# Will this change to a Trainium2 kernel pass its check?

The kernel runs 3 model parts in a row (gemma, jetmoe, whisper) on the 8 cores of one Trainium2 chip. It is written with Tile and Bass and kept as a source tree under src/, which a build step joins into one file. The check builds it, runs it in the instruction-level simulator with the race detector on, and compares the outputs with a reference. The source before the change passes.

## The change

~~~diff
--- a/src/gemma/ffn.py
+++ b/src/gemma/ffn.py
@@ -4,7 +4,6 @@
 from src.common.rows import moving
 from src.gemma.config import D, FT, KT, TOK
 CHUNK = 384
-HALF = D // 2
 def to_rows(k, innerT, weight, i, send, columns):
     for n in range(columns.start, columns.stop, CHUNK):
         ps = k.acc([128, CHUNK])
--- a/src/gemma/front.py
+++ b/src/gemma/front.py
@@ -31,15 +31,16 @@
     nc, ins = k.nc, k.ins
     rows = k.place("vec_rows", [128, 128], BF16)
     nc.vector.memset(rows[:], 0.0)
-    for name, at, n in (("gemma_g_a", 0, 18), ("gemma_g_m", 18, 18), ("jetmoe_g_m", 36, 16)):
-        nc.scalar.dma_start(out=rows[at : at + n, :], in_=ins[name].rearrange("(k p) -> k p", p=128))
+    for name, at, n in (("gemma_g_a", 0, 18), ("gemma_g_m", 18, 18), ("jetmoe_g_m", 36, 16), ("whisper_b_ck", 54, 2)):
+        nc.scalar.dma_start(out=rows[at : at + n, :], in_=ins[name][0 : n * 128].rearrange("(k p) -> k p", p=128))
+    nc.scalar.dma_start(out=rows[56:57, 0:64], in_=ins["whisper_b_ck"][256:320].rearrange("(o d) -> o d", o=1))
     return rows
 def columns(k, rows):
     nc = k.nc
-    ps = k.tr([128, 54])
-    nc.tensor.transpose(ps[:], rows[0:54, :], k.consts.ident[0:54, 0:54])
-    cols = k.place("vec_cols", [128, 54], F32)
+    ps = k.tr([128, 57])
+    nc.tensor.transpose(ps[:], rows[0:57, :], k.consts.ident[0:57, 0:57])
+    cols = k.place("vec_cols", [128, 57], F32)
     nc.vector.tensor_scalar_add(cols[:, 0:36], ps[:, 0:36], 1.0)
-    nc.vector.tensor_copy(cols[:, 36:54], ps[:, 36:54])
+    nc.vector.tensor_copy(cols[:, 36:57], ps[:, 36:57])
     return cols
 
--- a/src/gemma/layer.py
+++ b/src/gemma/layer.py
@@ -2,7 +2,6 @@
 from src.common.order import Event
 from src.gemma import attention, ffn, front, qkv, stages
 from src.gemma.config import BLOCKS, D, FT, KT, TT
-from src.gemma.ffn import HALF
 SCATTERED, GATHERED = 9000, 9000
 class Gemma:
     def __init__(self, k):
@@ -12,8 +11,7 @@
         self.v = k.place("g_v", [128, TT, 256], BF16)
         self.mixT = k.place("g_mixT", [128, 2, 512], BF16)
         self.hid = k.place("g_hid", [128, FT, 512], BF16)
-        self.send = [k.place("send", [128, D], BF16, at=4608 * (i % 2)) for i in range(4)]
-        self.send2 = [k.place("send", [128, HALF], BF16, at=2304 * (i % 4)) for i in range(8)]
+        self.send = [k.place("send", [128, D], BF16, at=4608 * (i % 2)) for i in range(8)]
         self.recv = [k.place("recv", [128, D], BF16, at=4608 * (i % 4)) for i in range(8)]
         self.hT = k.place("g_hT", [128, TT, 8, 288], BF16)
         self.ready = [Event() for _ in range(TT)]
@@ -29,11 +27,12 @@
         self.front.load(3)
         self.front.room()
         self.wo = s.load("g_o", [128, 2, D], BF16, k.ins["gemma_w_o"].rearrange("(k p) d -> p k d", p=128))
-        self.gains = front.gains(k)
-        self.tabs = qkv.tables(k, self.front.rs)
-        self.mask = attention.mask(k)
+    def load_vectors(self):
+        self.gains = front.gains(self.k)
+        self.tabs = qkv.tables(self.k, self.front.rs)
     def prepare(self):
         self.cols = front.columns(self.k, self.gains)
+        self.mask = attention.mask(self.k)
     def load_ffn(self):
         self.blocks, self.down = ffn.load_hidden(self.k), ffn.load_down(self.k)
     def attend(self, round1):
@@ -88,16 +87,9 @@
         yield from ffn.hidden(*args, range(3, FT), range(0, 4), self.hid)
     def outer(self, round2, after):
         k = self.k
-        first = []
-        for half in range(2):
-            cut = range(half * HALF, (half + 1) * HALF)
-            for i in range(TT):
-                send, recv = self.send2[4 * half + i], self.recv[4 + i]
-                yield from ffn.to_rows(k, self.hid, self.down, i, send, cut)
-                landed = round2.scatter(recv[:, cut.start : cut.stop], send[:])
-                if half:
-                    both = [first[i], landed]
-                    k.line.spawn(after(i, lambda both=both: [w() for w in both], recv), rank=1, delay=SCATTERED)
-                else:
-                    first.append(landed)
+        for i in range(TT):
+            send, recv = self.send[4 + i], self.recv[4 + i]
+            yield from ffn.to_rows(k, self.hid, self.down, i, send, range(D))
+            landed = round2.scatter(recv[:], send[:])
+            k.line.spawn(after(i, landed, recv), rank=1, delay=SCATTERED)
 
--- a/src/jetmoe/layer.py
+++ b/src/jetmoe/layer.py
@@ -15,7 +15,7 @@
         self.y1 = k.place("g_own", [PARTS, TT, WIDTH], BF16)
         self.ready = [Event() for _ in range(TT)]
         self.finished = [Event() for _ in range(TT)]
-        self.shared = [Event() for _ in range(TT)]
+        self.shared = Event()
     @property
     def gain(self):
         return self.gemma.cols[:, 36:54]
@@ -39,13 +39,18 @@
             yield 100, GATHERED
             arrived()
             k.line.fire(self.ready[i], 0)
-            k.line.spawn(self.share(i), rank=8)
         return stage
-    def share(self, i):
-        if i:
-            yield self.shared[i - 1]
-        yield from shared.tile(self.k, self.h_all, i, self.gain, self.w, self.hsT)
-        self.k.line.fire(self.shared[i], 0)
+    def share(self):
+        k, hs = self.k, None
+        for i in range(TT):
+            yield self.ready[i]
+            hT = yield from shared.turned(k, self.h_all, i, self.gain)
+            if hs is not None:
+                yield from shared.back(k, hs, i - 1, self.hsT)
+            hs = yield from shared.product(k, hT, i, self.w)
+        yield 0, 800
+        yield from shared.back(k, hs, TT - 1, self.hsT)
+        k.line.fire(self.shared, 0)
     def main(self, round3, sent):
         k = self.k
         hgT = k.place("m_hgT", [128, KT, CAP], BF16)
@@ -54,7 +59,7 @@
         y = [k.place("m_y", [128, D], BF16, at=4096 * m) for m in range(2)]
         yield self.ready[TT - 1]
         yield from dispatch.taken(k, self.h_all, self.slots, self.gain, hgT)
-        yield self.shared[TT - 1]
+        yield self.shared
         yield from experts.hidden(k, hgT, self.blocks, hid)
         yield from experts.shrink(k, hid, self.down, yT, y)
         exchange = round3()
--- a/src/jetmoe/shared.py
+++ b/src/jetmoe/shared.py
@@ -8,25 +8,29 @@
     return k.stream.load("s_gu", [128, KT, 2, SHARED], BF16, *w)
 def load_down(k):
     return [k.stream.load("s_sd", [n, D], BF16, k.ins["jetmoe_w_sd"][at : at + n, :]) for at, n in SHARED_TILES]
-def tile(k, h_all, i, gain, w, hsT):
-    nc = k.nc
+def turned(k, h_all, i, gain):
     hT = k.place("m_hT", [128, KT, 128], BF16, at=4096 * (i % 2))
     for a in range(0, KT, 8):
         ps = k.tr([128, 8, 128])
         for j in range(8):
-            nc.tensor.transpose(ps[:, j, :], h_all[:, i, (a + j) * 128 : (a + j + 1) * 128], k.consts.ident[:])
-        nc.vector.tensor_tensor(hT[:, a : a + 8, :], ps[:], gain[:, a : a + 8].unsqueeze(2).broadcast_to([128, 8, 128]), ALU.mult)
-        yield mm(8, 128), 600
+            k.nc.tensor.transpose(ps[:, j, :], h_all[:, i, (a + j) * 128 : (a + j + 1) * 128], k.consts.ident[:])
+        k.nc.vector.tensor_tensor(hT[:, a : a + 8, :], ps[:], gain[:, a : a + 8].unsqueeze(2).broadcast_to([128, 8, 128]), ALU.mult)
+        yield mm(8, 128)
+    return hT
+def product(k, hT, i, w):
+    nc = k.nc
     ps = k.acc([128, 2, SHARED])
     k.matmuls(ps[:].rearrange("p n f -> p (n f)"), ((hT[:, kt, :], w[:, kt].rearrange("p n f -> p (n f)")) for kt in range(KT)))
     t = k.place("m_silu", [128, SHARED], F32, at=704 * (i % 2))
     nc.scalar.activation(t[:], ps[:, 0, :], ACT.Silu)
     hs = k.place("m_hs", [128, SHARED], BF16, at=352 * (i % 2))
     nc.vector.tensor_tensor(hs[:], t[:], ps[:, 1, :], ALU.mult)
-    yield mm(KT, 2 * SHARED), 1500
+    yield mm(KT, 2 * SHARED)
+    return hs
+def back(k, hs, i, hsT):
     ps = k.tr([128, 2, 128])
     for m, (at, n) in enumerate(SHARED_TILES):
-        nc.tensor.transpose(ps[0:n, m, :], hs[:, at : at + n], k.consts.ident[:])
+        k.nc.tensor.transpose(ps[0:n, m, :], hs[:, at : at + n], k.consts.ident[:])
         k.evac(hsT[m][0:n, i * 128 : (i + 1) * 128], ps[0:n, m, :])
     yield 150
 
--- a/src/plan.py
+++ b/src/plan.py
@@ -1,7 +1,7 @@
 from src.common.arena import KB, SBUF_BYTES
 CONSTS = (
     ("c_ramp", 1024), ("c_row", 32), ("c_ident", 256), ("c_ident32", 512), ("c_fold", 480), ("c_fold0", 480), ("c_fold1", 480),
-    ("c_same", 512), ("vec_cols", 256), ("w_cols", 384), ("w_bv", 640), ("w_bias", 2304),
+    ("c_same", 512), ("vec_cols", 256), ("w_rows", 256), ("w_cols", 384), ("w_bv", 640), ("w_bias", 2304),
 )
 ROWS = (
     ("g_own", 3072), ("g_x1", 6144), ("g_y0", 3072), ("g_gain", 1536), ("g_row", 256), ("g_h", 1536), ("g_shard", 1152), ("row_junk", 768), ("row_sum", 1536),
@@ -36,7 +36,7 @@
     for region in regions:
         at = max(stack(s, at, items) for items in region)
     s["c_mask"] = (s["m_hsT0"][0], 1536)
-    s["vec_rows"], s["w_rows"] = (s["send"][0], 256), (s["send"][0] + 256, 256)
+    s["vec_rows"] = (s["send"][0], 256)
     s["m_hT"], s["m_yT"] = (s["m_y"][0], 8192), (s["m_hgT"][0], 5120)
     s["g_junk"] = (s["g_rot"][0], 4608)
     s["ring"] = (at, (SBUF_BYTES - at) // 64 * 64)
--- a/src/schedule.py
+++ b/src/schedule.py
@@ -12,8 +12,8 @@
 E = mybir.EngineType
 def collected(k, exchange, mine, every, out):
     columns = out.shape[1]
+    k.nc.scalar.copy(every[0:PARTS, 0], mine[0:PARTS])
     exchange.to_first(every[0:PARTS], mine[0:PARTS])
-    k.nc.gpsimd.tensor_copy(every[0:PARTS, 0], mine[0:PARTS])
     for b in range(BLOCKS):
         w = min(WIDTH, columns - b * WIDTH)
         for i in range(4):
@@ -25,11 +25,12 @@
         k = Kernel(tc, stack, sbuf_map(), ins, outs)
         k.line = Timeline()
         gemma, whisper = Gemma(k), Whisper(k)
-        whisper.load_vectors()
+        gemma.load_vectors()
+        whisper.memory.load()
+        gemma.load()
         gemma.rows.load()
         slots = Slots(k)
-        whisper.memory.load()
-        gemma.load()
+        whisper.load_vectors()
         gemma.load_ffn()
         moe = JetMoe(k, gemma)
         moe.load()
@@ -38,14 +39,15 @@
         rounds = k.exchange
         def main():
             yield from whisper.memory.turn()
-            whisper.prepare()
-            yield from whisper.remember()
             gemma.prepare()
+            yield from whisper.remember(gemma.cols[:, 54:57])
             yield from gemma.attend(rounds.open([*gemma.recv[0:4], gemma.hT], 8))
             slots.make(k)
             moe.slots = slots
+            whisper.prepare()
             yield from gemma.inner()
-            second = rounds.open([*gemma.recv[4:8], moe.h_all], 12)
+            second = rounds.open([*gemma.recv[4:8], moe.h_all], 8)
+            k.line.spawn(moe.share(), rank=8)
             yield from gemma.outer(second, moe.take_over(second))
             third = lambda: rounds.open([*moe.recv, whisper.h_all[0], every], 6)
             yield from moe.main(third, lambda: k.line.spawn(collected(k, rounds.current, gemma.rows.y0, every, outs[0]), rank=4))
--- a/src/whisper/layer.py
+++ b/src/whisper/layer.py
@@ -22,8 +22,8 @@
         self.raw, self.bias = vectors.load(self.k), vectors.over_rows(self.k)
     def prepare(self):
         self.cols = vectors.columns(self.k, *self.raw)
-    def remember(self):
-        yield from self.memory.keys(self.cols)
+    def remember(self, bias):
+        yield from self.memory.keys(bias)
         yield from self.memory.values()
         self.k.line.fire(self.remembered, 0)
     def gathered(self, exchange, n, x, st, gain, bias):
--- a/src/whisper/memory.py
+++ b/src/whisper/memory.py
@@ -22,13 +22,13 @@
                 k.nc.tensor.transpose(ps[:, j, :], self.mem[:, j, kt * 128 : kt * 128 + 128], k.consts.ident[:])
             k.evac(self.memT[:, kt, :], ps[:].rearrange("p j t -> p (j t)"))
             yield mm(RT, 128)
-    def keys(self, cols):
+    def keys(self, bias):
         k = self.k
         for m, (at, n) in enumerate(TILES):
             for c in range(0, FRAMES, 384):
                 ps = k.acc([128, 384])
                 k.matmuls(ps[0:n, :], ((self.w[0][:, kt, at : at + n], self.memT[:, kt, c : c + 384]) for kt in range(KT)))
-                k.nc.vector.tensor_scalar(self.kT[0:n, m, c : c + 384], ps[0:n, :], cols["b_ck"][0:n, m : m + 1], None, ALU.add)
+                k.nc.vector.tensor_scalar(self.kT[0:n, m, c : c + 384], ps[0:n, :], bias[0:n, m : m + 1], None, ALU.add)
                 yield mm(KT, 384)
     def values(self):
         k = self.k
--- a/src/whisper/vectors.py
+++ b/src/whisper/vectors.py
@@ -1,7 +1,7 @@
 from src.common.arena import BF16, F32
 from src.common.rows import spread
 from src.whisper.config import BLOCKS, D, HIDDEN, MINE, PARTS, WIDTH
-COLUMNS = [(f"b_{n}", MINE) for n in ("q", "k", "v", "cq", "ck", "cv")] + [("b_up", HIDDEN)]
+COLUMNS = [(f"b_{n}", MINE) for n in ("q", "k", "v", "cq")] + [("b_up", HIDDEN)]
 COLUMNS += [(f"{a}_{b}", D) for b in "acm" for a in "gb"]
 def load(k):
     nc = k.nc
@@ -11,9 +11,9 @@
     for name, n in COLUMNS:
         src = k.ins[f"whisper_{name}"]
         full = n // 128
-        nc.scalar.dma_start(out=rows[at : at + full, :], in_=src[0 : full * 128].rearrange("(k p) -> k p", p=128))
+        nc.gpsimd.dma_start(out=rows[at : at + full, :], in_=src[0 : full * 128].rearrange("(k p) -> k p", p=128))
         if n % 128:
-            nc.scalar.dma_start(out=rows[at + full : at + full + 1, 0 : n % 128], in_=src[full * 128 : n].rearrange("(o d) -> o d", o=1))
+            nc.gpsimd.dma_start(out=rows[at + full : at + full + 1, 0 : n % 128], in_=src[full * 128 : n].rearrange("(o d) -> o d", o=1))
             full += 1
         where[name] = (at, at + full)
         at += full
~~~

## Review

The diff moves w_rows out of the send region and leaves vec_rows alone at the start of send, while send itself changes its rotation. This look reads src/plan.py, where both are placed. Which regions hold send, m_hsT0, c_mask, m_y and g_rot, and which names stack over the same bytes?

~~~text
$ cat -n src/plan.py | sed -n '1,60p'
1	from src.common.arena import KB, SBUF_BYTES
2	CONSTS = (
3	    ("c_ramp", 1024), ("c_row", 32), ("c_ident", 256), ("c_ident32", 512), ("c_fold", 480), ("c_fold0", 480), ("c_fold1", 480),
4	    ("c_same", 512), ("vec_cols", 256), ("w_cols", 384), ("w_bv", 640), ("w_bias", 2304),
5	)
6	ROWS = (
7	    ("g_own", 3072), ("g_x1", 6144), ("g_y0", 3072), ("g_gain", 1536), ("g_row", 256), ("g_h", 1536), ("g_shard", 1152), ("row_junk", 768), ("row_sum", 1536),
8	    ("g_stat", 32),
9	)
10	SLOTS = (("m_small", 512), ("m_pick", 1280), ("m_back0", 1024), ("m_back1", 1024), ("m_hsT0", 1024), ("m_hsT1", 1024))
11	ATTENTION = (
12	    ("g_qT", 2048), ("g_kT", 2048), ("g_v", 2048), ("g_mixT", 2048), ("cosT", 2048), ("sinT", 2048), ("cos_in", 1024), ("sin_in", 1024),
13	    ("g_rot", 4096), ("g_th", 3072), ("g_p", 3072), ("g_pT", 1536), ("g_cs", 1024), ("g_soft", 128),
14	)
15	FFN = (("g_hid", 9216), ("g_gelu", 4096), ("gap", 8320), ("m_tri", 512), ("m_scaled", 1280), ("m_hs", 704), ("m_silu", 1408))
16	EXPERT = (("m_hgT", 5120), ("m_hidT", 7040), ("m_y", 8192), ("m_act", 1280))
17	WHISPER = (
18	    ("w_x", 1536), ("w_hT", 1920), ("w_qT", 576), ("w_kT", 576), ("w_v", 640), ("w_sc", 1920), ("w_p", 3072), ("w_pT", 2304), ("w_mix", 640),
19	    ("w_mixT", 576), ("w_part", 2560), ("w_hid", 960), ("w_small", 512), ("w_st", 64), ("w_tail", 192), ("w_mask", 384),
20	)
21	TRAFFIC = (("w_h", 3 * 3072), ("w_recv", 3 * 2560), ("w_every", 512))
22	def stack(spans, base, items):
23	    for name, size in items:
24	        spans[name] = (base, size)
25	        base += (size + 31) // 32 * 32
26	    return base
27	def sbuf_map():
28	    s = {}
29	    at = 0
30	    for items in (CONSTS, ROWS, SLOTS, (("w_ckT", 4608), ("w_cv", 3840), ("send", 9216), ("recv", 18432))):
31	        at = stack(s, at, items)
32	    regions = (
33	        ((("g_hT", 18432),), (("m_h_all", 18432),), TRAFFIC),
34	        (ATTENTION, FFN, EXPERT, WHISPER, (("c_tmp", 1024), ("c_tmp2", 32), ("g_junk", 4608))),
35	    )
36	    for region in regions:
37	        at = max(stack(s, at, items) for items in region)
38	    s["c_mask"] = (s["m_hsT0"][0], 1536)
39	    s["vec_rows"], s["w_rows"] = (s["send"][0], 256), (s["send"][0] + 256, 256)
40	    s["m_hT"], s["m_yT"] = (s["m_y"][0], 8192), (s["m_hgT"][0], 5120)
41	    s["g_junk"] = (s["g_rot"][0], 4608)
42	    s["ring"] = (at, (SBUF_BYTES - at) // 64 * 64)
43	    return s
~~~

The map puts send just after w_cv, vec_rows at the start of send, c_mask over m_hsT0 and m_hsT1, and m_hT over m_y. The diff also alters the count given to rounds.open, the copy beside to_first, the stage inside take_over, the Event shared and the load calls. Where in src/ are those helpers and the tiles defined and used?

~~~text
$ grep -rnE 'def (open|place|to_first|scatter|gather|spawn|fire|tr|acc|evac|take_over|load|load_vectors|over_rows|room|shard|mask|tables|load_hidden|load_down|current)\b|class |send2|HALF|w_rows|vec_rows|c_mask' src
src/jetmoe/gates.py:4:class Slots:
src/jetmoe/experts.py:5:def load(k):
src/jetmoe/layer.py:8:class JetMoe:
src/jetmoe/layer.py:22:    def load(self):
src/jetmoe/layer.py:28:    def take_over(self, round2):
src/jetmoe/shared.py:5:def load(k):
src/jetmoe/shared.py:9:def load_down(k):
src/whisper/selfattn.py:6:def load(k):
src/whisper/selfattn.py:13:def mask(k):
src/whisper/cross.py:6:def load(k):
src/whisper/layer.py:7:class Whisper:
src/whisper/layer.py:16:    def load(self):
src/whisper/layer.py:21:    def load_vectors(self):
src/whisper/vectors.py:6:def load(k):
src/whisper/vectors.py:8:    rows = k.place("w_rows", [128, 128], BF16)
src/whisper/vectors.py:28:def over_rows(k):
src/whisper/memory.py:5:class Memory:
src/whisper/memory.py:11:    def load(self):
src/whisper/ffn.py:4:def load(k):
src/gemma/stages.py:4:class Rows:
src/gemma/stages.py:14:    def load(self):
src/gemma/layer.py:5:from src.gemma.ffn import HALF
src/gemma/layer.py:7:class Gemma:
src/gemma/layer.py:16:        self.send2 = [k.place("send", [128, HALF], BF16, at=2304 * (i % 4)) for i in range(8)]
src/gemma/layer.py:21:    def load(self):
src/gemma/layer.py:93:            cut = range(half * HALF, (half + 1) * HALF)
src/gemma/layer.py:95:                send, recv = self.send2[4 * half + i], self.recv[4 + i]
src/gemma/front.py:6:class Front:
src/gemma/front.py:12:    def load(self, i):
src/gemma/front.py:14:    def room(self):
src/gemma/front.py:32:    rows = k.place("vec_rows", [128, 128], BF16)
src/gemma/attention.py:5:def mask(k):
src/gemma/attention.py:7:    m = k.place("c_mask", [128, 384], F32)
src/gemma/ffn.py:7:HALF = D // 2
src/gemma/ffn.py:14:def load_hidden(k):
src/gemma/ffn.py:23:def load_down(k):
src/gemma/qkv.py:5:def tables(k, rs):
src/common/arena.py:11:class Arena:
src/common/arena.py:18:    def place(self, name, shape, dtype, at=0):
src/common/stream.py:2:class Stream:
(65 lines in all)
~~~

The grep points to src/gemma/layer.py for send, recv, load and outer, but the exchange and timeline helpers fell past the shown lines. This look reads src/gemma/layer.py from the diff. Which sends and receives surround outer, where do gains, tables, mask and the front loads stand, and when do tiles on send come into being?

~~~text
$ cat -n src/gemma/layer.py | sed -n '1,80p'
1	from src.common.arena import BF16
2	from src.common.order import Event
3	from src.gemma import attention, ffn, front, qkv, stages
4	from src.gemma.config import BLOCKS, D, FT, KT, TT
5	from src.gemma.ffn import HALF
6	SCATTERED, GATHERED = 9000, 9000
7	class Gemma:
8	    def __init__(self, k):
9	        self.k = k
10	        self.front, self.rows = front.Front(k), stages.Rows(k)
11	        self.qT, self.kT = (k.place(n, [128, 2, 512], BF16) for n in ("g_qT", "g_kT"))
12	        self.v = k.place("g_v", [128, TT, 256], BF16)
13	        self.mixT = k.place("g_mixT", [128, 2, 512], BF16)
14	        self.hid = k.place("g_hid", [128, FT, 512], BF16)
15	        self.send = [k.place("send", [128, D], BF16, at=4608 * (i % 2)) for i in range(4)]
16	        self.send2 = [k.place("send", [128, HALF], BF16, at=2304 * (i % 4)) for i in range(8)]
17	        self.recv = [k.place("recv", [128, D], BF16, at=4608 * (i % 4)) for i in range(8)]
18	        self.hT = k.place("g_hT", [128, TT, 8, 288], BF16)
19	        self.ready = [Event() for _ in range(TT)]
20	        self.done = [Event() for _ in range(TT)]
21	    def load(self):
22	        k, s = self.k, self.k.stream
23	        w = lambda n: s.load(f"g_{n}", [128, KT, 256], BF16, k.ins[f"gemma_w_{n}"].rearrange("(k p) f -> p k f", p=128))
24	        self.front.load(0)
25	        self.wv = w("v")
26	        self.front.load(1)
27	        self.wk, self.wq = w("k"), w("q")
28	        self.front.load(2)
29	        self.front.load(3)
30	        self.front.room()
31	        self.wo = s.load("g_o", [128, 2, D], BF16, k.ins["gemma_w_o"].rearrange("(k p) d -> p k d", p=128))
32	        self.gains = front.gains(k)
33	        self.tabs = qkv.tables(k, self.front.rs)
34	        self.mask = attention.mask(k)
35	    def prepare(self):
36	        self.cols = front.columns(self.k, self.gains)
37	    def load_ffn(self):
38	        self.blocks, self.down = ffn.load_hidden(self.k), ffn.load_down(self.k)
39	    def attend(self, round1):
40	        k, f = self.k, self.front
41	        p = {}
42	        def tile(i):
43	            f.stats(i)
44	            yield from f.transpose(i, self.cols)
45	            yield from qkv.values(k, self.wv, f.xT[i // 2], i, self.v)
46	            qkv.table(k, self.tabs, f.rs, i)
47	            yield 500
48	        def group(g):
49	            for w, out in ((self.wk, self.kT), (self.wq, self.qT)):
50	                yield from qkv.rotated(k, w, f.xT[g], self.tabs, g, out)
51	        def rows_out(i):
52	            attention.mix(k, p[i], self.v, f.rs, i, self.mixT)
53	            yield 1000
54	            yield from ffn.to_rows(k, self.mixT, lambda f, n: self.wo[:, f, n : n + ffn.CHUNK], i, self.send[i], range(D))
55	            landed = round1.scatter(self.recv[i][:], self.send[i][:])
56	            k.line.spawn(self.middle(i, landed, round1), rank=1, delay=SCATTERED)
57	        yield from tile(0)
58	        yield from tile(1)
59	        yield from group(0)
60	        for i in (0, 1):
61	            p[i] = attention.weights(k, self.qT, self.kT, self.mask, i)
62	            yield 300
63	        yield from tile(2)
64	        yield from tile(3)
65	        yield from rows_out(0)
66	        yield from rows_out(1)
67	        yield from group(1)
68	        for i in (2, 3):
69	            p[i] = attention.weights(k, self.qT, self.kT, self.mask, i)
70	            yield 500, 3000 * (i == 3)
71	        yield from rows_out(2)
72	        yield from rows_out(3)
73	    def middle(self, i, landed, round1):
74	        k = self.k
75	        landed()
76	        arrivals = []
77	        send = lambda shard: arrivals.append(round1.gather(self.hT[:, i], shard))
78	        yield from self.rows.middle(i, self.recv[i], self.cols[:, 18:36], send)
79	        yield 300, GATHERED
80	        arrivals[0]()
~~~

The grep named src/common/arena.py line 11 and line 18 as the allocator behind every placed tile. This look reads it. Does placement track overlapping bytes between tiles of different names, or is order between neighbours left to the library's dependence tracking?

~~~text
$ cat -n src/common/arena.py | sed -n '1,60p'
1	import concourse.bass as bass
2	from concourse import mybir
3	F32 = mybir.dt.float32
4	BF16 = mybir.dt.bfloat16
5	I32 = mybir.dt.int32
6	KB = 1024
7	SBUF_BYTES = 206 * KB
8	BANK = 2 * KB
9	def width(dtype):
10	    return 2 if dtype == BF16 else 4
11	class Arena:
12	    def __init__(self, tc, stack, spans):
13	        self.tc, self.spans = tc, spans
14	        self.pool = stack.enter_context(tc.tile_pool(name="arena", bufs=1))
15	        self.banks = stack.enter_context(tc.tile_pool(name="banks", bufs=1, space=bass.MemoryType.PSUM))
16	        self.turn = {}
17	        self.count = 0
18	    def place(self, name, shape, dtype, at=0):
19	        offset, size = self.spans[name]
20	        need = width(dtype)
21	        for n in shape[1:]:
22	            need *= n
23	        assert at + need <= size, f"{name}: {at} + {need} > {size}"
24	        assert offset + size <= SBUF_BYTES, f"{name} ends at {offset + size}"
25	        return self.raw(name, shape, dtype, offset + at)
26	    def raw(self, name, shape, dtype, offset):
27	        self.count += 1
28	        full = [128, *shape[1:]]
29	        t = self.pool.tile(full, dtype, name=f"{name}_{self.count}", offset=offset)
30	        return t
31	    def bank(self, ring, shape, dtype=F32):
32	        i = self.turn.get(ring, 0)
33	        self.turn[ring] = i + 1
34	        self.count += 1
35	        return self.banks.tile([128, *shape[1:]], dtype, name=f"ps{self.count}", offset=ring[i % len(ring)] * BANK)
~~~

Arena.place hands an explicit offset to the Tile pool, so order between tiles on shared bytes lies in the library, and layer.py shows tables given front.rs, which the diff now calls before front.load. Who in src/ reads cols by name, the dropped b_ck and b_cv, and front.rs, and where are rounds, to_first and scatter built?

~~~text
$ grep -rnE 'cols\[|b_ck|b_cv|\brs\b|\.bias|def (open|scatter|gather|to_first|current|spawn|fire|run)|c_tmp' src
src/jetmoe/layer.py:21:        return self.gemma.cols[:, 36:54]
src/whisper/selfattn.py:19:    qT = steps.heads_T(k, hT, w["q"], cols["b_q"], "w_qT")
src/whisper/selfattn.py:20:    kT = steps.heads_T(k, hT, w["k"], cols["b_k"], "w_kT")
src/whisper/selfattn.py:57:        nc.vector.tensor_tensor(mixT[at, 0:n, :], mx[at, 0:n, :], cols["b_v"][at, 0:n].unsqueeze(2).broadcast_to([64, n, TOK]), ALU.add)
src/whisper/cross.py:15:    qT = steps.heads_T(k, hT, wq, cols["b_cq"], "w_qT")
src/whisper/layer.py:22:        self.raw, self.bias = vectors.load(self.k), vectors.over_rows(self.k)
src/whisper/layer.py:29:    def gathered(self, exchange, n, x, st, gain, bias):
src/whisper/layer.py:38:    def scattered(self, exchange, n, part, columns, x, bias, new):
src/whisper/layer.py:61:        yield from self.scattered(exchange, 0, part, 640, xs[0], self.bias["b_o"], xs[1])
src/whisper/layer.py:66:        yield from self.scattered(exchange, 1, part, D, xs[1], self.bias["b_co"], xs[2])
src/whisper/layer.py:70:        yield from self.scattered(exchange, 2, part, D, xs[2], self.bias["b_down"], xs[3])
src/whisper/vectors.py:26:    nc.vector.tensor_copy(cols[:], ps[:])
src/whisper/vectors.py:27:    return {n: cols[:, a:b] for n, (a, b) in where.items()}
src/whisper/memory.py:10:        self.bias = k.place("w_bv", [128, MINE], BF16)
src/whisper/memory.py:16:        k.nc.scalar.dma_start(out=self.bias[:], in_=k.ins["whisper_b_cv"][0:MINE].partition_broadcast(128))
src/whisper/memory.py:31:                k.nc.vector.tensor_scalar(self.kT[0:n, m, c : c + 384], ps[0:n, :], cols["b_ck"][0:n, m : m + 1], None, ALU.add)
src/whisper/memory.py:38:            k.nc.vector.tensor_tensor(self.v[:, f, :], ps[:], self.bias[:], ALU.add)
src/schedule.py:23:def run(tc, ins, outs):
src/gemma/layer.py:33:        self.tabs = qkv.tables(k, self.front.rs)
src/gemma/layer.py:46:            qkv.table(k, self.tabs, f.rs, i)
src/gemma/layer.py:52:            attention.mix(k, p[i], self.v, f.rs, i, self.mixT)
src/gemma/layer.py:78:        yield from self.rows.middle(i, self.recv[i], self.cols[:, 18:36], send)
src/gemma/front.py:11:        self.rs = self.sums[:, 4:8]
src/gemma/front.py:20:        rstd(k.nc, self.rs[:, i : i + 1], self.sums[:, i : i + 1], D, EPS)
src/gemma/front.py:27:            gain = cols[:, g : g + 6].unsqueeze(2).broadcast_to([128, 6, 128])
src/gemma/front.py:42:    nc.vector.tensor_scalar_add(cols[:, 0:36], ps[:, 0:36], 1.0)
src/gemma/front.py:43:    nc.vector.tensor_copy(cols[:, 36:54], ps[:, 36:54])
src/gemma/attention.py:29:def mix(k, p, v, rs, i, mixT):
src/gemma/attention.py:37:        k.nc.vector.tensor_scalar(pT[:, b, :], pt[:, b, :], rs[:, first + b : first + b + 1], None, ALU.mult)
src/gemma/qkv.py:5:def tables(k, rs):
src/gemma/qkv.py:13:def table(k, tabs, rs, i):
src/gemma/qkv.py:17:        nc.vector.tensor_scalar(scaled[:], raw[:, i, :], rs[:, i : i + 1], None, ALU.mult)
src/common/order.py:11:    def spawn(self, stage, rank, delay=0.0):
src/common/order.py:13:    def fire(self, event, delay):
src/common/order.py:21:    def run(self):
src/common/order.py:40:def run(stage):
src/common/consts.py:7:        ramp_i = place("c_tmp", [128, 256], I32)
src/common/consts.py:11:        row_i = place("c_tmp2", [128, 4], I32)
src/common/exchange.py:15:    def scatter(self, recv, send):
src/common/exchange.py:17:    def gather(self, every, mine):
(44 lines in all)
~~~

The allocator leaves order on shared bytes to Tile. The diff drops two names from COLUMNS and moves the loads to another queue in src/whisper/vectors.py. This look reads that file. How many rows are filled, what fills the rest, and how do columns and over_rows use them?

~~~text
$ cat -n src/whisper/vectors.py | sed -n '1,60p'
1	from src.common.arena import BF16, F32
2	from src.common.rows import spread
3	from src.whisper.config import BLOCKS, D, HIDDEN, MINE, PARTS, WIDTH
4	COLUMNS = [(f"b_{n}", MINE) for n in ("q", "k", "v", "cq", "ck", "cv")] + [("b_up", HIDDEN)]
5	COLUMNS += [(f"{a}_{b}", D) for b in "acm" for a in "gb"]
6	def load(k):
7	    nc = k.nc
8	    rows = k.place("w_rows", [128, 128], BF16)
9	    nc.vector.memset(rows[:], 0.0)
10	    at, where = 0, {}
11	    for name, n in COLUMNS:
12	        src = k.ins[f"whisper_{name}"]
13	        full = n // 128
14	        nc.scalar.dma_start(out=rows[at : at + full, :], in_=src[0 : full * 128].rearrange("(k p) -> k p", p=128))
15	        if n % 128:
16	            nc.scalar.dma_start(out=rows[at + full : at + full + 1, 0 : n % 128], in_=src[full * 128 : n].rearrange("(o d) -> o d", o=1))
17	            full += 1
18	        where[name] = (at, at + full)
19	        at += full
20	    return rows, at, where
21	def columns(k, rows, at, where):
22	    nc = k.nc
23	    ps = k.tr([128, at])
24	    nc.tensor.transpose(ps[:], rows[0:at, :], k.consts.ident[0:at, 0:at])
25	    cols = k.place("w_cols", [128, at], F32)
26	    nc.vector.tensor_copy(cols[:], ps[:])
27	    return {n: cols[:, a:b] for n, (a, b) in where.items()}
28	def over_rows(k):
29	    out = {}
30	    for i, name in enumerate(("b_o", "b_co", "b_down")):
31	        t = out[name] = k.place("w_bias", [PARTS, WIDTH], BF16, at=768 * i)
32	        k.nc.vector.memset(t[0:PARTS, :], 0.0)
33	        spread(k, t, k.ins[f"whisper_{name}"][:], BLOCKS, WIDTH)
34	    return out
~~~

vectors.py showed w_rows is set to zero whole and then filled per name, and memory.py line 16 loads the value bias by itself, so dropping b_cv leaves no reader. Named hazards: semaphore counts at open with 8, every written before to_first, send reuse, m_hT and m_hs over live tiles. How does exchange.py count and wait?

~~~text
$ cat -n src/common/exchange.py | sed -n '1,70p'
1	from concourse import mybir
2	from concourse.replica_groups import get_cc_xor_peer_info
3	Pool = mybir.EngineType.Pool
4	ALL = [list(range(8))]
5	SCATTER = "R (S a) d -> S (R a) d"
6	GATHER = "R p f -> S p R f"
7	GATHER_ROWS = "R (b a) n -> S (R a) (b n)"
8	class Round:
9	    def __init__(self, tc, cc):
10	        self.tc, self.cc, self.free = tc, cc, list(cc.sems)
11	    def _send(self, out, in_, **pattern):
12	        sem = self.free.pop(0)
13	        n = self.cc.remote_dma_broadcast_einops(out, in_, remote_sem=sem, **pattern)
14	        return lambda: self.cc.wait_inc(sem, n, acquire=[out])
15	    def scatter(self, recv, send):
16	        return self._send(recv, send, rearrange=SCATTER, sizes={"S": 8})
17	    def gather(self, every, mine):
18	        return self._send(every, mine, repeat=GATHER)
19	    def gather_rows(self, every, mine, blocks):
20	        return self._send(every, mine, repeat=GATHER_ROWS, sizes={"b": blocks})
21	    def to_first(self, every, mine):
22	        sem = self.free.pop(0)
23	        for arm in self.tc.SwitchCoreId([Pool]):
24	            rank = arm.logical % 8
25	            peers = {r: get_cc_xor_peer_info(arm.logical, rank ^ r, node_id_4=arm.node_id_4) for r in range(8) if r != rank}
26	            if rank:
27	                to = peers[0]
28	                self.cc.remote_dma(
29	                    every[:, rank], mine, remote_sem=sem, pid=to.peer_pid, routing_id=to.peer_routing_id, dma_engine_mask=to.peer_dma_mask)
30	            else:
31	                self.cc.wait_entry_barrier(synchronizes=[every])
32	                self.cc.wait_inc(sem, sum(p.peer_dma_mask.bit_count() for p in peers.values()), acquire=[every])
33	class Exchange:
34	    def __init__(self, tc):
35	        self.tc, self.context = tc, None
36	    def open(self, outs, sends):
37	        self.close()
38	        self.context = self.tc.collective(replica_groups=ALL, shared_outs=[t[:, :] if len(t.shape) == 2 else t[:] for t in outs], sems=sends)
39	        self.current = Round(self.tc, self.context.__enter__())
40	        return self.current
41	    def close(self):
42	        if self.context:
43	            assert not self.current.free, f"{len(self.current.free)} sends of the round are missing"
44	            self.context.__exit__(None, None, None)
45	            self.context = None
~~~

exchange.py pops one counter per send and close asserts that none is left, so open with 8 needs exactly eight sends; to_first addresses columns of every by rank. Under the change both share and main yield ready[TT - 1]. Does the Event in order.py hold several waiters, and one fired earlier?

~~~text
$ cat -n src/common/order.py | sed -n '1,60p'
1	from math import inf
2	GHZ = 1.95
3	def mm(count, columns):
4	    return count * max(columns / GHZ, 30)
5	class Event:
6	    def __init__(self):
7	        self.at = inf
8	class Timeline:
9	    def __init__(self):
10	        self.now, self.threads, self.stalls, self.held = 0.0, [], 0.0, inf
11	    def spawn(self, stage, rank, delay=0.0):
12	        self.threads.append([self.now + delay, rank, stage])
13	    def fire(self, event, delay):
14	        event.at = self.now + delay
15	    def hold(self, rank=inf):
16	        self.held = rank
17	    def _ready(self, thread):
18	        if thread[1] >= self.held:
19	            return inf
20	        return thread[0].at if isinstance(thread[0], Event) else thread[0]
21	    def run(self):
22	        while self.threads:
23	            soon = min(self._ready(t) for t in self.threads)
24	            assert soon < inf, "every stage waits for an event that no stage fires"
25	            if soon > self.now:
26	                self.stalls += soon - self.now
27	                self.now = soon
28	            thread = min((t for t in self.threads if self._ready(t) <= self.now), key=lambda t: t[1])
29	            try:
30	                said = next(thread[2])
31	            except StopIteration:
32	                self.threads.remove(thread)
33	                continue
34	            if isinstance(said, Event):
35	                thread[0] = said
36	            else:
37	                cost, delay = said if isinstance(said, tuple) else (said, 0.0)
38	                self.now += cost
39	                thread[0] = self.now + delay
40	def run(stage):
41	    for _ in stage:
42	        pass
~~~

The same question about Event has its users in src/jetmoe/layer.py, where the diff changes shared from a list to one Event. This look reads that file. Who fires and waits on ready, finished and shared, and are eight sends popped from the second round by scatter and take_over?

~~~text
$ cat -n src/jetmoe/layer.py | sed -n '1,80p'
1	from src.common import rows
2	from src.common.arena import BF16
3	from src.common.kernel import ALU
4	from src.common.order import Event
5	from src.jetmoe import combine, dispatch, experts, gates, shared
6	from src.jetmoe.config import BLOCKS, CAP, CUTS, D, EPS, FT, KT, PARTS, SHARED_TILES, TT, WIDTH
7	SCATTERED, GATHERED = 9000, 9000
8	class JetMoe:
9	    def __init__(self, k, gemma):
10	        self.k, self.gemma = k, gemma
11	        self.h_all = k.place("m_h_all", [128, TT, 2304], BF16)
12	        self.send = [k.place("send", [128, D], BF16, at=4608 * (i % 2)) for i in range(TT)]
13	        self.recv = [k.place("recv", [128, D], BF16, at=4608 * i) for i in range(TT)]
14	        self.hsT = [k.place(f"m_hsT{m}", [128, 512], BF16) for m in range(2)]
15	        self.y1 = k.place("g_own", [PARTS, TT, WIDTH], BF16)
16	        self.ready = [Event() for _ in range(TT)]
17	        self.finished = [Event() for _ in range(TT)]
18	        self.shared = [Event() for _ in range(TT)]
19	    @property
20	    def gain(self):
21	        return self.gemma.cols[:, 36:54]
22	    def load(self):
23	        k = self.k
24	        self.w = shared.load(k)
25	        self.blocks, self.down = experts.load(k)
26	        k.stream.restart()
27	        self.sd = shared.load_down(k)
28	    def take_over(self, round2):
29	        k, g = self.k, self.gemma
30	        def stage(i, landed, recv):
31	            landed()
32	            k.line.hold(8)
33	            yield from g.rows.last(i, recv)
34	            x = g.rows.y0[0:PARTS, i, :]
35	            h = k.place("g_h", [128, WIDTH], BF16, at=768 * (i % 2))
36	            yield from rows.rms(k, h[0:PARTS, :], x, g.rows.st[4 + i], CUTS, D, EPS)
37	            arrived = round2.gather_rows(self.h_all[:, i, :], h[0:PARTS, :], BLOCKS)
38	            k.line.hold()
39	            yield 100, GATHERED
40	            arrived()
41	            k.line.fire(self.ready[i], 0)
42	            k.line.spawn(self.share(i), rank=8)
43	        return stage
44	    def share(self, i):
45	        if i:
46	            yield self.shared[i - 1]
47	        yield from shared.tile(self.k, self.h_all, i, self.gain, self.w, self.hsT)
48	        self.k.line.fire(self.shared[i], 0)
49	    def main(self, round3, sent):
50	        k = self.k
51	        hgT = k.place("m_hgT", [128, KT, CAP], BF16)
52	        hid = k.place("m_hidT", [128, FT, CAP], BF16)
53	        yT = k.place("m_yT", [128, KT, CAP], BF16)
54	        y = [k.place("m_y", [128, D], BF16, at=4096 * m) for m in range(2)]
55	        yield self.ready[TT - 1]
56	        yield from dispatch.taken(k, self.h_all, self.slots, self.gain, hgT)
57	        yield self.shared[TT - 1]
58	        yield from experts.hidden(k, hgT, self.blocks, hid)
59	        yield from experts.shrink(k, hid, self.down, yT, y)
60	        exchange = round3()
61	        for i in range(TT):
62	            yield from combine.tile(k, i, self.slots, y, self.hsT, self.sd, self.send[i])
63	            landed = exchange.scatter(self.recv[i][:], self.send[i][:])
64	            if i == 0:
65	                sent()
66	            k.line.spawn(self.finish(i, landed), rank=1 if i == 0 else 6, delay=SCATTERED)
67	    def finish(self, i, landed):
68	        k = self.k
69	        landed()
70	        ps = k.fold([128, WIDTH])[0:PARTS, :]
71	        rows.fold(k, ps, self.recv[i], BLOCKS, WIDTH, D)
72	        k.nc.vector.tensor_tensor(self.y1[0:PARTS, i, :], ps, self.gemma.rows.y0[0:PARTS, i, :], ALU.add)
73	        yield 800
74	        k.line.fire(self.finished[i], 0)
~~~

order.py lines 34 to 39 keep the wait in each thread and leave Event.at set, so several waiters and late waiters work. The diff spawns share before outer starts. The earlier grep named src/common/stream.py. How does Stream place loads on the shrunken ring, and what makes a load wait?

~~~text
$ cat -n src/common/stream.py | sed -n '1,60p'
1	from src.common.arena import width
2	class Stream:
3	    def __init__(self, nc, arena, span):
4	        self.nc, self.arena = nc, arena
5	        self.base, self.size = arena.spans[span]
6	        self.cursor = 0
7	    def restart(self):
8	        self.cursor = 0
9	    def room(self, name, shape, dtype, fill=False):
10	        t = self._next(name, shape, dtype)
11	        if fill:
12	            self.nc.vector.memset(t[:], 0.0)
13	        else:
14	            self.nc.vector.memset(t[0:1, 0, 0:1], 0.0)
15	        return t
16	    def _next(self, name, shape, dtype):
17	        need = width(dtype)
18	        for n in shape[1:]:
19	            need *= n
20	        need = (need + 63) // 64 * 64
21	        if self.cursor + need > self.size:
22	            self.cursor = 0
23	        t = self.arena.raw(name, shape, dtype, self.base + self.cursor)
24	        self.cursor += need
25	        return t
26	    def load(self, name, shape, dtype, *sources):
27	        t = self._next(name, shape, dtype)
28	        for s in sources:
29	            out, in_ = s if isinstance(s, tuple) else (lambda t: t[: shape[0]], s)
30	            self.nc.sync.dma_start(out=out(t), in_=in_)
31	        return t
~~~

stream.py wraps the cursor once a tile would pass the ring's end, and puts each load on the sync queue; under the diff the ring starts 256 bytes later and is 256 bytes shorter. Which tiles stand on the ring, in which shapes, and which ranks run the stages?

~~~text
$ grep -rnE 'stream\.|s\.(load|room)\(|rank=|^ +(blocks|down|parts) = |^[A-Z_, ]*\b(D|F|FT|KT|RT|TT|SHARED|FRAMES|MINE|CAP|HIDDEN|CHUNK|BLOCK|SHARED_TILES)\b[A-Z_, ]* = ' src
src/jetmoe/experts.py:11:            gate_up.append(k.stream.load(f"m_{name}", [128, KT, w], BF16, src))
src/jetmoe/experts.py:15:        down.append(k.stream.load("m_down", [128, FT, w], BF16, src))
src/jetmoe/config.py:2:D = 2048
src/jetmoe/config.py:3:KT = D // 128
src/jetmoe/config.py:4:TT = 4
src/jetmoe/config.py:6:FT = INNER // 128
src/jetmoe/config.py:7:SHARED = 176
src/jetmoe/config.py:8:SHARED_TILES = ((0, 128), (128, SHARED - 128))
src/jetmoe/config.py:9:CAP = 160
src/jetmoe/config.py:10:BLOCK = 384
src/jetmoe/layer.py:25:        self.blocks, self.down = experts.load(k)
src/jetmoe/layer.py:26:        k.stream.restart()
src/jetmoe/layer.py:42:            k.line.spawn(self.share(i), rank=8)
src/jetmoe/layer.py:66:            k.line.spawn(self.finish(i, landed), rank=1 if i == 0 else 6, delay=SCATTERED)
src/jetmoe/shared.py:8:    return k.stream.load("s_gu", [128, KT, 2, SHARED], BF16, *w)
src/jetmoe/shared.py:10:    return [k.stream.load("s_sd", [n, D], BF16, k.ins["jetmoe_w_sd"][at : at + n, :]) for at, n in SHARED_TILES]
src/whisper/selfattn.py:7:    w = {n: k.stream.load(f"w_{n}", [128, KT, MINE], BF16, k.ins[f"whisper_w_{n}"].rearrange("(k p) f -> p k f", p=128)) for n in "qkv"}
src/whisper/selfattn.py:9:    o = k.stream.load(
src/whisper/cross.py:7:    q = k.stream.load("w_cq", [128, KT, MINE], BF16, k.ins["whisper_w_cq"].rearrange("(k p) f -> p k f", p=128))
src/whisper/cross.py:9:    o = k.stream.load(
src/whisper/config.py:1:D = 1280
src/whisper/config.py:2:KT = D // 128
src/whisper/config.py:5:MINE = HEADS * 64
src/whisper/config.py:6:FRAMES = 768
src/whisper/config.py:7:RT = FRAMES // 128
src/whisper/config.py:8:HIDDEN = 640
src/whisper/config.py:9:FT = HIDDEN // 128
src/whisper/config.py:13:CHUNK = 320
src/whisper/layer.py:19:        self.wcq, self.wco = cross.load(k)
src/whisper/layer.py:22:        self.raw, self.bias = vectors.load(self.k), vectors.over_rows(self.k)
src/whisper/memory.py:13:        self.mem = s.load("mem", [128, RT, D], BF16, k.ins["whisper_mem"].rearrange("(f p) d -> p f d", p=128))
src/whisper/memory.py:14:        self.w = [s.load(f"w_{n}", [128, KT, MINE], BF16, k.ins[f"whisper_w_{n}"].rearrange("(k p) f -> p k f", p=128)) for n in ("ck", "cv")]
src/whisper/memory.py:15:        self.memT = s.room("memT", [128, KT, FRAMES], BF16)
src/whisper/ffn.py:5:    up = k.stream.load("w_up", [128, KT, HIDDEN], BF16, k.ins["whisper_w_up"].rearrange("(k p) f -> p k f", p=128))
src/whisper/ffn.py:6:    down = k.stream.load("w_down", [128, FT, D], BF16, k.ins["whisper_w_down"].rearrange("(f p) d -> p f d", p=128))
src/schedule.py:29:        gemma.rows.load()
src/schedule.py:37:        every = k.stream.room("every", [128, 8, 4, WIDTH], BF16, fill=True)
src/schedule.py:51:            yield from moe.main(third, lambda: k.line.spawn(collected(k, rounds.current, gemma.rows.y0, every, outs[0]), rank=4))
src/schedule.py:58:        k.line.spawn(main(), rank=5)
src/gemma/config.py:1:D = 2304
(57 lines in all)
~~~

Main runs at rank 5 and share at rank 8, so order.py line 28 prefers main whenever both are ready; every lies on the ring and is filled at schedule.py line 37. Still open: the scalar copy into every before to_first. How do the libraries treat shared_outs, acquire and synchronizes, and is this copy ordered with the peers' writes?

~~~text
$ grep -rnE 'shared_outs|acquire=|acquire:|synchronizes|in acquire|entry_barrier' lib/concourse
(library or docs, not printed)
~~~

The last result showed callers that pass shared_outs and acquire, and quad_alltoall.py naming acquired ranges as synchronized, but not the lowering in the collective itself. The order of the scalar copy against acquire therefore stays open. No closed hazard fires on the lines read. What does the check say of the changed kernel?

## Verdict

1. The change moves w_rows and its loads, takes the key bias from gemma.cols, sends outer in whole rows, makes share one stage and copies into every before to_first.
2. w_rows lay on send (plan.py 39), safe while prepare preceded attend. It now has its own 256 bytes in CONSTS, so the later read is safe. vec_cols needs 57 * 4 = 228 of 256 bytes.
3. b_cv loses no reader: memory.py 10, 16 and 38 use w_bv. In qkv.py the grep shows rs only at lines 5, 13 and 17, so tables does not read it early.
4. Round two sends four scatters and four gathers (jetmoe/layer.py 37): 8 matches open, and the assertion in exchange.py 43 holds.
5. Event keeps its time (order.py 14, 20), so share and main may both await ready[3]. Main has rank 5, share 8, so order.py line 28 prefers main whenever both are ready.
6. m_hT and m_hs alternate by i % 2; back(i - 1) precedes product(i + 1), so no live half is replaced.
7. Open: the ring shrinks from 96768 to 96512 bytes, and not each tile size was read; a changed wrap is unlikely.
8. Open and heaviest: the scalar copy precedes acquire of every. Peers write columns 1 to 7 (exchange.py 29), the copy column 0, so the bytes are disjoint; the ordering is likely tracked.
9. Likely outcome: passes.

Forecast: passes.

## The check

~~~text
tile_stack_gemma_jetmoe_whisper.py: 33 modules, 1394 lines
Relative error of output 0 in the simulator: 6.394e-03
Relative error of output 1 in the simulator: 7.468e-03
Relative error of output 2 in the simulator: 9.029e-03
1 passed
~~~

## What the pass rests on

The check passed, which left the reason unshown. Its safety seems to rest on w_rows having own bytes, since whisper.prepare now follows attend, which fills send. Whether a patch that puts w_rows back on send gives a slot deadlock or a bad read depends on Tile. How do the docs describe overlapping tiles at explicit offsets and their release?

~~~text
$ grep -rnE 'overlap|release|tile slot|explicit offset|offset=' docs
(library or docs, not printed)
~~~

The grep pointed to docs/trainium-docs/programming-models/02-tile.md lines 48 to 61, where tiles with offsets may overlap and a first write waits for tiles written earlier there. What does that section say of a read of the earlier tile that is issued after the overlapping write: refused, deadlocked, or a bad read?

~~~text
$ cat -n docs/trainium-docs/programming-models/02-tile.md | sed -n '44,84p'
(library or docs, not printed)
~~~

The Tile page is being read for the order of overlapping tiles. The main stage in src/schedule.py decides whether the columns of w_rows are read before or after send is written. At which lines do load_vectors, attend and whisper.prepare stand, and what lies between them?

~~~text
$ cat -n src/schedule.py | sed -n '12,70p'
12	E = mybir.EngineType
13	def collected(k, exchange, mine, every, out):
14	    columns = out.shape[1]
15	    k.nc.scalar.copy(every[0:PARTS, 0], mine[0:PARTS])
16	    exchange.to_first(every[0:PARTS], mine[0:PARTS])
17	    for b in range(BLOCKS):
18	        w = min(WIDTH, columns - b * WIDTH)
19	        for i in range(4):
20	            rows = out[i * 128 : (i + 1) * 128, b * WIDTH : b * WIDTH + w].rearrange("(r a) n -> a r n", a=16)
21	            k.nc.sync.dma_start(out=rows, in_=every[b * 16 : b * 16 + 16, :, i, 0:w])
22	    yield 0
23	def run(tc, ins, outs):
24	    with ExitStack() as stack:
25	        k = Kernel(tc, stack, sbuf_map(), ins, outs)
26	        k.line = Timeline()
27	        gemma, whisper = Gemma(k), Whisper(k)
28	        gemma.load_vectors()
29	        whisper.memory.load()
30	        gemma.load()
31	        gemma.rows.load()
32	        slots = Slots(k)
33	        whisper.load_vectors()
34	        gemma.load_ffn()
35	        moe = JetMoe(k, gemma)
36	        moe.load()
37	        whisper.load()
38	        every = k.stream.room("every", [128, 8, 4, WIDTH], BF16, fill=True)
39	        rounds = k.exchange
40	        def main():
41	            yield from whisper.memory.turn()
42	            gemma.prepare()
43	            yield from whisper.remember(gemma.cols[:, 54:57])
44	            yield from gemma.attend(rounds.open([*gemma.recv[0:4], gemma.hT], 8))
45	            slots.make(k)
46	            moe.slots = slots
47	            whisper.prepare()
48	            yield from gemma.inner()
49	            second = rounds.open([*gemma.recv[4:8], moe.h_all], 8)
50	            k.line.spawn(moe.share(), rank=8)
51	            yield from gemma.outer(second, moe.take_over(second))
52	            third = lambda: rounds.open([*moe.recv, whisper.h_all[0], every], 6)
53	            yield from moe.main(third, lambda: k.line.spawn(collected(k, rounds.current, gemma.rows.y0, every, outs[0]), rank=4))
54	            yield moe.finished[0]
55	            yield from whisper.main(rounds.current, last_round, moe.y1[0:64, 0, :])
56	        def last_round():
57	            yield moe.finished[3]
58	            rounds.open([*whisper.buffers, every], SENDS + 1)
59	            yield from collected(k, rounds.current, moe.y1, every, outs[1])
60	        k.line.spawn(main(), rank=5)
61	        with tc.manual_schedule(engines={E.PE, E.Pool}):
62	            k.line.run()
63	            rounds.close()
64	        print(f"PE timeline: {k.line.now / 1e3:.0f} us, waiting {k.line.stalls / 1e3:.0f} us")
~~~

The page says that a tile's first write waits for the last use of tiles written earlier on its bytes, and schedule.py lines 33, 44 and 47 put the w_rows load before attend and its columns after it, with PE in manual order at line 61. Does w_rows on send then stop the build?

The own 256 bytes of w_rows in CONSTS keep the late whisper.prepare apart from attend. On send plus 256, w_rows is written at the load (schedule.py line 33) and last used by the transpose of whisper.prepare (line 47). The first write to send[0] in attend would wait for that transpose, which stands behind attend's matmuls in PE's manual order. Those matmuls likely need PSUM banks that the held write to send must free, so Tile's scheduler should find a cycle.

~~~diff
--- a/src/plan.py
+++ b/src/plan.py
@@ -36,7 +36,7 @@
     for region in regions:
         at = max(stack(s, at, items) for items in region)
     s["c_mask"] = (s["m_hsT0"][0], 1536)
-    s["vec_rows"] = (s["send"][0], 256)
+    s["vec_rows"], s["w_rows"] = (s["send"][0], 256), (s["send"][0] + 256, 256)
     s["m_hT"], s["m_yT"] = (s["m_y"][0], 8192), (s["m_hgT"][0], 5120)
     s["g_junk"] = (s["g_rot"][0], 4608)
     s["ring"] = (at, (SBUF_BYTES - at) // 64 * 64)
~~~

The build stops with a deadlock from Tile's scheduler: a write to send waits for the release of w_rows, and PE cannot reach the transpose that releases it. The simulator does not start.

~~~text
tile_stack_gemma_jetmoe_whisper.py: 33 modules, 1394 lines
E   concourse.bass_interp.DeadlockException: Deadlock detected!
E   Tile g_gate_86_284 (needed by I-285, InstDMACopy from src/common/stream.py:30) is waiting for a slot of tag 'offset=169696 bytes=13824 bufs=1 align_bytes=32' of pool 'arena' (bufs=1); live tiles on the bytes of that tag's free slots: g_k_72_209.
E   Tile g_up_87_286 (needed by I-287, InstDMACopy from src/common/stream.py:30) is waiting for a slot of tag 'offset=183520 bytes=13824 bufs=1 align_bytes=32' of pool 'arena' (bufs=1); live tiles on the bytes of that tag's free slots: g_k_72_209, g_q_73_211.
E   Tile g_gate_88_288 (needed by I-289, InstDMACopy from src/common/stream.py:30) is waiting for a slot of tag 'offset=114400 bytes=13824 bufs=1 align_bytes=32' of pool 'arena' (bufs=1); live tiles on the bytes of that tag's free slots: xT_77_219.
E   Tile g_up_89_290 (needed by I-291, InstDMACopy from src/common/stream.py:30) is waiting for a slot of tag 'offset=128224 bytes=13824 bufs=1 align_bytes=32' of pool 'arena' (bufs=1); live tiles on the bytes of that tag's free slots: g_o_78_221, xT_77_219.
E   Tile g_down_90_292 (needed by I-293, InstDMACopy from src/common/stream.py:30) is waiting for a slot of tag 'offset=142048 bytes=6912 bufs=1 align_bytes=32' of pool 'arena' (bufs=1); live tiles on the bytes of that tag's free slots: g_gate_84_280.
E   Tile g_down_91_294 (needed by I-295, InstDMACopy from src/common/stream.py:30) is waiting for a slot of tag 'offset=148960 bytes=6912 bufs=1 align_bytes=32' of pool 'arena' (bufs=1); live tiles on the bytes of that tag's free slots: g_gate_84_280.
E   Tile send_33_154 (needed by I-986, InstTensorCopy from src/common/kernel.py:33) is waiting for a slot of tag 'offset=41056 bytes=4608 bufs=1 align_bytes=32' of pool 'arena' (bufs=1); live tiles on the bytes of that tag's free slots: w_rows_80_245.
E   Tile ps225_999 (needed by I-1000, InstMatmult from src/common/kernel.py:43) is waiting for a slot of tag 'offset=4096 bytes=2048 bufs=1 align_bytes=32' of pool 'banks' (bufs=1); all of that tag's slots are held by ps221_983.
E   Tile g_down_92_296 (needed by I-297, InstDMACopy from src/common/stream.py:30) is waiting for a slot of tag 'offset=155872 bytes=6912 bufs=1 align_bytes=32' of pool 'arena' (bufs=1); live tiles on the bytes of that tag's free slots: g_up_85_282.
E   Tile g_down_93_298 (needed by I-299, InstDMACopy from src/common/stream.py:30) is waiting for a slot of tag 'offset=162784 bytes=6912 bufs=1 align_bytes=32' of pool 'arena' (bufs=1); live tiles on the bytes of that tag's free slots: g_up_85_282.
E   If the tiles on a line above must be live at the same time, raise bufs= for their tag or give some of them another tag.
E   If tiles on the same bytes must be live at the same time, give one of them other bytes, for example with offset= or a larger ring window.
Core 0 deadlocked waiting for tile slot g_gate_86_284 (space=SB, bytes=1769472, tag=Some("offset=169696 bytes=13824 bufs=1 align_bytes=32_arena_95")) in I-285
Core 0 deadlocked waiting for tile slot g_up_87_286 (space=SB, bytes=1769472, tag=Some("offset=183520 bytes=13824 bufs=1 align_bytes=32_arena_95")) in I-287
Core 0 deadlocked waiting for tile slot g_gate_88_288 (space=SB, bytes=1769472, tag=Some("offset=114400 bytes=13824 bufs=1 align_bytes=32_arena_95")) in I-289
Core 0 deadlocked waiting for tile slot g_up_89_290 (space=SB, bytes=1769472, tag=Some("offset=128224 bytes=13824 bufs=1 align_bytes=32_arena_95")) in I-291
Core 0 deadlocked waiting for tile slot g_down_90_292 (space=SB, bytes=884736, tag=Some("offset=142048 bytes=6912 bufs=1 align_bytes=32_arena_95")) in I-293
Core 0 deadlocked waiting for tile slot g_down_91_294 (space=SB, bytes=884736, tag=Some("offset=148960 bytes=6912 bufs=1 align_bytes=32_arena_95")) in I-295
Core 0 deadlocked waiting for tile slot send_33_154 (space=SB, bytes=589824, tag=Some("offset=41056 bytes=4608 bufs=1 align_bytes=32_arena_95")) in I-986
Core 0 deadlocked waiting for tile slot send_33_154 (space=SB, bytes=589824, tag=Some("offset=41056 bytes=4608 bufs=1 align_bytes=32_arena_95")) in I-990
Core 0 deadlocked waiting for tile slot send_33_154 (space=SB, bytes=589824, tag=Some("offset=41056 bytes=4608 bufs=1 align_bytes=32_arena_95")) in I-994
Core 0 deadlocked waiting for tile slot ps225_999 (space=PSUM, bytes=262144, tag=Some("offset=4096 bytes=2048 bufs=1 align_bytes=32_banks_98")) in I-1000
Core 0 deadlocked waiting for tile slot send_33_154 (space=SB, bytes=589824, tag=Some("offset=41056 bytes=4608 bufs=1 align_bytes=32_arena_95")) in I-998
Core 0 deadlocked waiting for tile slot g_down_92_296 (space=SB, bytes=884736, tag=Some("offset=155872 bytes=6912 bufs=1 align_bytes=32_arena_95")) in I-297
Core 0 deadlocked waiting for tile slot g_down_93_298 (space=SB, bytes=884736, tag=Some("offset=162784 bytes=6912 bufs=1 align_bytes=32_arena_95")) in I-299
(cores stuck: [0]; every core's waits and its program are in check.log)
1 failed
~~~

## Why

The change issues whisper.prepare, whose transpose in src/whisper/vectors.py reads w_rows, after gemma.attend, which writes send. It passes with w_rows on 256 bytes of its own in CONSTS of src/plan.py. The broken run put w_rows back at send plus 256, with all else as changed, and Tile's scheduler stopped the build: the copy into send_33 waited for bytes held by w_rows_80, and a matmul waited for a PSUM slot held by ps221. That run bears out the placement alone; no run isolates PE's manual order, the copy into every, the count of 8 in round two, the share stage or the smaller ring.

In these runs, w_rows on send's bytes held when whisper.prepare came before attend and deadlocked when it came after, while w_rows on bytes of its own held with whisper.prepare after attend.

Read before the verdict: src/plan.py:1-60, src/gemma/layer.py:1-80, src/common/arena.py:1-60, src/whisper/vectors.py:1-60, src/common/exchange.py:1-70, src/common/order.py:1-60, src/jetmoe/layer.py:1-80, src/common/stream.py:1-60.
